# Will this change to a Trainium2 kernel pass its check?

The kernel runs 3 model parts in a row (fnetl, yuan, dsdec) on the 8 cores of one Trainium2 chip. It is written with Tile and Bass and kept as a source tree under src/, which a build step joins into one file. The check builds it, runs it in the instruction-level simulator with the race detector on, and compares the outputs with a reference. The source before the change passes.

## The change

~~~diff
--- a/src/common/exchange.py
+++ b/src/common/exchange.py
@@ -29,30 +29,35 @@
             yield
             assert not self.sems, f"{len(self.sems)} sends are missing"
             self.opened = None
-    def send(self, *parts):
+    def send(self, *parts, also=()):
         if not self.opened:
             with self.over(*(part.dst for part in parts)):
-                self._send(parts)
+                self._send(parts, also)
         else:
-            self._send(parts)
+            self._send(parts, also)
         self.tc.no_sync_barrier()
-    def _send(self, parts):
-        cc, waits = self.opened, []
-        for part in parts:
-            arrived = self.sems.pop(0)
-            if part.slot:
-                self._to_root(cc, arrived, part)
-            else:
-                waits.append((part, arrived, cc.remote_dma_broadcast_einops(part.dst, part.src, remote_sem=arrived, **part.form)))
-        for part, arrived, step in waits:
-            cc.wait_inc(arrived, step, acquire=[part.dst])
-    def _to_root(self, cc, arrived, part):
+    def _send(self, parts, also):
+        cc, parts = self.opened, [(part, self.sems.pop(0)) for part in parts]
+        rooted = [(part, arrived) for part, arrived in parts if part.slot]
+        steps = [
+            (part, arrived, cc.remote_dma_broadcast_einops(part.dst, part.src, remote_sem=arrived, **part.form))
+            for part, arrived in parts
+            if not part.slot
+        ]
+        for part, arrived, step in steps:
+            cc.wait_inc(arrived, step, acquire=[part.dst, *also], block_collective=bool(rooted))
+            also = ()
+        if rooted:
+            self._to_root(cc, rooted)
+    def _to_root(self, cc, parts):
         for arm in self.tc.SwitchCoreId([mybir.EngineType.Pool], n=ARMS):
             rank, root = place_of(arm)
             engines = get_dma_mask_from_physical(int(arm), root.phys)
-            cc.remote_dma(part.slot(rank), part.src, remote_sem=arrived, pid=root.pnc, routing_id=root.rid, dma_engine_mask=engines)
+            for part, arrived in parts:
+                cc.remote_dma(part.slot(rank), part.src, remote_sem=arrived, pid=root.pnc, routing_id=root.rid, dma_engine_mask=engines)
             if rank == 0:
-                cc.wait_inc(arrived, sum(masks_to_root(arm)), acquire=[part.dst])
+                for part, arrived in parts:
+                    cc.wait_inc(arrived, sum(masks_to_root(arm)), acquire=[part.dst])
     def on_root(self, engines):
         for arm in self.tc.SwitchCoreId(engines, n=ARMS):
             if place_of(arm)[0] == 0:
--- a/src/common/plan.py
+++ b/src/common/plan.py
@@ -93,7 +93,8 @@
     "SG": ("W9", 0, (128, 2, 320), bf),
     "Y1T0": ("W8", 0, (128, 8, 40), bf),
     "Y1T1": ("W8", 640, (128, 8, 40), bf),
-    "Y1G": ("B", 0, (40, 8, 2, 1024), bf),
+    "Y1G0": ("D", 0, (40, 8, 1024), bf),
+    "Y1G1": ("B", 0, (40, 8, 1024), bf),
     "Y1R0": ("W11", 0, (128, 1024), bf),
     "Y1R1": ("W11", 2048, (128, 1024), bf),
     "XM": ("W11", 0, (128, 16, 24), bf),
@@ -139,6 +140,6 @@
     "MX3": ("W13", 2112, (128, 2, 24), bf),
     "LNT": ("W13", 2208, (128, 5, 3), bf),
     "PD": ("W13", 2240, (128, 3), bf),
-    "LNB": ("D", 14592, (128, 512), bf),
+    "LNB": ("W13", 64, (3, 512), bf),
 }
 
--- a/src/dsdec/stage_ffn.py
+++ b/src/dsdec/stage_ffn.py
@@ -31,7 +31,6 @@
                 nc.scalar.preload_act_table(ACTF.Silu)
                 act.hold(nc.vector, known)
                 dve.tick(nc.vector.tensor_copy(a["X4"][:], x4))
-                pe.hold(nc.sync)
             if m % 3 == 2:
                 full.append(pe.tick(ins))
         dve.chain()
--- a/src/schedule.py
+++ b/src/schedule.py
@@ -25,11 +25,13 @@
     yuan(kit)
     dsdec(kit)
     assert not kit.stream.pending, kit.stream.pending[0].key
-def gather_halves(kit, name, *more):
-    kit.exchange.send(*(gather(flat(kit.arena[f"{name}{part}"]), kit.arena[f"IN{part}"][:]) for part in range(2)), *more)
+def gather_halves(kit, name, *more, also=()):
+    halves = (gather(flat(kit.arena[f"{name}{part}"]), kit.arena[f"IN{part}"][:]) for part in range(2))
+    kit.exchange.send(*halves, *more, also=also)
 def scatter_parts(kit):
     kit.exchange.send(*(scatter(kit.arena[f"OUT{part}"][:], kit.arena[f"SUM{part}"][:]) for part in range(2)))
 def store(kit, out, rows):
+    out = out.rearrange("(r p) f -> p r f", r=8)
     for _ in kit.exchange.on_root([mybir.EngineType.SP]):
         kit.nc.sync.dma_start(out, rows)
 def fnetl(kit):
@@ -44,11 +46,11 @@
     prepare.turn_angles(kit, (0, 1))
     prepare.zero_short_block(kit)
     stage_attention.run(kit)
-    store(kit, kit.outs[0][:, :].rearrange("(r p) f -> p r f", r=8), a["Y0G"][:])
     with kit.exchange.over(*a.get("SUM0", "SUM1", "IN0", "IN1", "RATE")):
         scatter_parts(kit)
         yuan_norm.run(kit)
-        gather_halves(kit, "H2T", gather(a["LNR"][:, 80:120], a["RATE"][:]))
+        gather_halves(kit, "H2T", gather(a["LNR"][:, 80:120], a["RATE"][:]), also=[a["Y0G"][:]])
+    store(kit, kit.outs[0][:, :], a["Y0G"][:])
     yuan_ffn.run(kit)
     last_rows = [gather(a["P24"][:, part].rearrange("p m t -> p (m t)"), a[f"GX{part}"][:]) for part in range(2)]
     rows = [scatter(a[f"OUT{part}"][:], a[f"IN{part}"][:]) for part in range(2)]
@@ -62,16 +64,19 @@
     stage_queries.run(kit)
     send(scatter_tokens(a["QS"][:], a["GQ"][:]))
     stage_finish.run(kit, 0)
-    stage_attend.run(kit)
-    send(*(scatter_rows(a["CTX"][32 * b : 32 * b + 16, :], a["GC"][8 * b : 8 * b + 8]) for b in range(3)))
+    rows = [to_root(a[f"Y1R{h}"][:40, :], a[f"Y1G{h}"][:], lambda r, h=h: a[f"Y1G{h}"][:, r, :]) for h in range(2)]
+    contexts = [scatter_rows(a["CTX"][32 * b : 32 * b + 16, :], a["GC"][8 * b : 8 * b + 8]) for b in range(3)]
+    with kit.exchange.over(a["Y1G0"], *(part.dst for part in contexts)):
+        send(rows[0])
+        stage_attend.run(kit)
+        store(kit, kit.outs[1][:, :1024], a["Y1G0"][:])
+        send(*contexts)
     stage_finish.run(kit, 1)
     stage_out.run(kit)
-    y1 = a["Y1G"]
-    rows = [to_root(a[f"Y1R{h}"][:40, :], y1[:], lambda r, h=h: y1[:, r, h, :]) for h in range(2)]
-    send(gather(flat(a["OS"]), a["GO"][:]), *rows)
+    send(gather(flat(a["OS"]), a["GO"][:]), rows[1])
+    store(kit, kit.outs[1][:, 1024:], a["Y1G1"][:])
     dsdec_ffn.run(kit)
     send(*(to_root(flat(a[f"FS{part}"]), a[f"IN{part}"][:], lambda r, part=part: a[f"IN{part}"][:, r, 0:192]) for part in range(2)))
-    store(kit, kit.outs[1][:, :].rearrange("(r p) (h f) -> p r h f", r=8, h=2), y1[:])
     dsdec_finish.run(kit)
     for part in range(2):
         cols = slice(1024 * part, 1024 * part + 1024)
~~~

## Review

The diff moves Y1G0 to region D at offset 0, Y1G1 to B and LNB to W13 at offset 64. This look at src/common/plan.py asks where the regions B, D, W11 and W13 lie and which other tiles share those bytes.

~~~text
$ cat -n src/common/plan.py | sed -n '1,80p'
1	from concourse import mybir
2	bf, f32 = mybir.dt.bfloat16, mybir.dt.float32
3	REGIONS = {
4	    "K": 7552,
5	    "A": 44032,
6	    "B": 32768,
7	    "C": 24576,
8	    "D": 16384,
9	    "F": 27648,
10	    "H": 12288,
11	    "OUT": 10240,
12	    "IN": 10240,
13	    "W1": 2560,
14	    "W2": 6144,
15	    "W6": 4864,
16	    "W7": 1280,
17	    "W8": 1280,
18	    "W9": 1664,
19	    "W11": 4096,
20	    "W12": 768,
21	    "W13": 2304,
22	}
23	PLACES = {
24	    "CB": ("K", 0, (128, 640), bf),
25	    "ONES_B": ("K", 1280, (128, 128), bf),
26	    "IDF": ("K", 1536, (128, 128), f32),
27	    "VECB": ("K", 2048, (128, 108), bf),
28	    "YGA": ("K", 2272, (128, 16), f32),
29	    "EPS": ("K", 2336, (128, 1), f32),
30	    "TURN3": ("K", 2368, (128, 2), bf),
31	    "COS2": ("K", 2400, (128, 320), bf),
32	    "SIN2": ("K", 3040, (128, 320), bf),
33	    "M3": ("K", 3680, (128, 128), bf),
34	    "STAT": ("K", 4064, (128, 64), f32),
35	    "LNR": ("K", 4320, (128, 160), f32),
36	    "GCR": ("K", 4960, (3, 512), bf),
37	    "QP": ("K", 5984, (128, 5, 3, 32), bf),
38	    "MASK": ("K", 7488, (128, 1), f32),
39	    "ZERO": ("K", 6976, (128, 256), bf),
40	    "X": ("A", 0, (128, 5, 1024), bf),
41	    "CD": ("A", 10240, (128, 8, 1024), bf),
42	    "SD": ("A", 26624, (128, 8, 1024), bf),
43	    "CT": ("C", 0, (128, 2, 640), bf),
44	    "X1R": ("C", 0, (128, 8, 80), f32),
45	    "CTT": ("C", 2560, (128, 5, 160), bf),
46	    "PT": ("C", 4160, (128, 8, 2, 80), bf),
47	    "XO": ("C", 6720, (128, 1024), bf),
48	    "TABF": ("C", 8768, (128, 512), f32),
49	    "VECR": ("C", 10816, (128, 128), bf),
50	    "CSN": ("C", 11584, (80, 2, 4, 64), bf),
51	    "Y0R": ("C", 13120, (128, 1024), bf),
52	    "H1": ("C", 15360, (128, 4, 640), bf),
53	    "WU1": ("D", 0, (128, 8, 512), bf),
54	    "WD1": ("D", 8192, (128, 4, 1024), bf),
55	    "FOLD": ("H", 0, (128, 4, 256), bf),
56	    "VS": ("W1", 0, (128, 8, 80), f32),
57	    "CV": ("W2", 0, (128, 8, 80), f32),
58	    "SQ": ("W2", 2560, (128, 8, 80), bf),
59	    "X1B0": ("W2", 3840, (128, 4, 80), bf),
60	    "X1B1": ("W2", 4480, (128, 4, 80), bf),
61	    "VB": ("W7", 0, (128, 8, 80), bf),
62	    "Y0T": ("W8", 0, (128, 8, 80), bf),
63	    "Y0G": ("F", 0, (80, 8, 1024), bf),
64	    "SUM0": ("H", 2048, (128, 8, 320), bf),
65	    "SUM1": ("H", 7168, (128, 8, 320), bf),
66	    "OUT0": ("OUT", 0, (128, 8, 320), bf),
67	    "OUT1": ("OUT", 5120, (128, 8, 320), bf),
68	    "IN0": ("IN", 0, (128, 8, 320), bf),
69	    "IN1": ("IN", 5120, (128, 8, 320), bf),
70	    "WG": ("A", 0, (128, 16, 688), bf),
71	    "WU": ("A", 22016, (128, 16, 688), bf),
72	    "WQ": ("B", 0, (128, 16, 256), bf),
73	    "WK": ("B", 8192, (128, 16, 256), bf),
74	    "WV": ("B", 16384, (128, 16, 256), bf),
75	    "WO": ("B", 24576, (128, 2, 2048), bf),
76	    "WDN": ("C", 0, (128, 6, 2048), bf),
77	    "ZN": ("W12", 0, (128, 8, 40), bf),
78	    "GZ": ("IN", 0, (128, 8, 320), bf),
79	    "GZC": ("IN", 5120, (128, 8, 320), bf),
80	    "PTT": ("D", 0, (128, 2, 3, 320), bf),
~~~

The region sizes and placements count in bytes on each partition: D holds 16384 bytes, and Y1G0 at 8 x 1024 x 2 bytes fills all of them on its 40 partitions, so it overlaps PTT (line 80) and each later D tile. This look asks which other tiles the table puts in D, B and W13, and how plan.py closes.

~~~text
$ cat -n src/common/plan.py | sed -n '81,150p'
81	    "V": ("D", 3840, (128, 3, 256), bf),
82	    "P": ("D", 5376, (128, 2, 3, 320), bf),
83	    "QK": ("D", 9216, (128, 4, 320), bf),
84	    "AB": ("D", 11776, (128, 2, 2, 320), bf),
85	    "MIX": ("D", 14336, (128, 2, 320), bf),
86	    "X2": ("W1", 0, (128, 16, 40), f32),
87	    "GT": ("W2", 0, (128, 2, 2, 320), bf),
88	    "RATE": ("W7", 0, (128, 8, 40), f32),
89	    "SQ2": ("W2", 2560, (128, 16, 40), bf),
90	    "H2T0": ("W2", 3840, (128, 8, 40), bf),
91	    "H2T1": ("W2", 4480, (128, 8, 40), bf),
92	    "HID": ("W6", 0, (128, 6, 320), bf),
93	    "SG": ("W9", 0, (128, 2, 320), bf),
94	    "Y1T0": ("W8", 0, (128, 8, 40), bf),
95	    "Y1T1": ("W8", 640, (128, 8, 40), bf),
96	    "Y1G": ("B", 0, (40, 8, 2, 1024), bf),
97	    "Y1R0": ("W11", 0, (128, 1024), bf),
98	    "Y1R1": ("W11", 2048, (128, 1024), bf),
99	    "XM": ("W11", 0, (128, 16, 24), bf),
100	    "P24": ("W7", 0, (128, 2, 8, 24), bf),
101	    "WG3": ("A", 0, (128, 16, 684), bf),
102	    "WU3": ("A", 21888, (128, 16, 684), bf),
103	    "LATT": ("B", 0, (128, 4, 3, 1024), bf),
104	    "ROTT": ("B", 24576, (128, 3, 1024), bf),
105	    "WQ3": ("D", 0, (128, 16, 384), bf),
106	    "WKV": ("D", 12288, (128, 16, 72), bf),
107	    "LAT": ("F", 0, (128, 3, 8, 512), bf),
108	    "ROT": ("F", 24576, (128, 3, 8, 64), bf),
109	    "WUK": ("H", 0, (128, 4, 256), bf),
110	    "WUV": ("H", 2048, (128, 4, 256), bf),
111	    "WUKT": ("B", 30720, (128, 2, 512), bf),
112	    "WO3": ("H", 4096, (128, 2, 2048), bf),
113	    "GX0": ("W2", 0, (128, 8, 192), bf),
114	    "GX1": ("W2", 3072, (128, 8, 192), bf),
115	    "X3T": ("W12", 0, (128, 16, 24), bf),
116	    "GO": ("OUT", 0, (128, 8, 384), bf),
117	    "X4": ("W1", 0, (128, 16, 24), f32),
118	    "DR": ("W2", 0, (128, 576), f32),
119	    "SQ3": ("W2", 2560, (128, 16, 24), bf),
120	    "H3T": ("W2", 3840, (128, 16, 24), bf),
121	    "PR": ("W6", 0, (128, 1040), bf),
122	    "PRT": ("W6", 2080, (128, 9, 96), bf),
123	    "CTX": ("W6", 3808, (128, 512), bf),
124	    "OS": ("W7", 0, (128, 16, 24), bf),
125	    "Y2T": ("W8", 0, (128, 16, 24), bf),
126	    "SG3": ("W9", 0, (128, 6, 24), bf),
127	    "GT3": ("W2", 0, (128, 2, 6, 24), f32),
128	    "FS0": ("W9", 576, (128, 8, 24), bf),
129	    "FS1": ("W9", 960, (128, 8, 24), bf),
130	    "HID3": ("W9", 1344, (128, 6, 24), bf),
131	    "Y2R0": ("W11", 0, (128, 1024), bf),
132	    "Y2R1": ("W11", 2048, (128, 1024), bf),
133	    "QS": ("OUT", 0, (24, 1224), bf),
134	    "GQ": ("OUT", 2464, (24, 1224), bf),
135	    "KT": ("W13", 0, (128, 3), bf),
136	    "GC": ("OUT", 6144, (24, 2, 512), bf),
137	    "GCT": ("W13", 1152, (128, 2, 4, 24), bf),
138	    "QB": ("W13", 1920, (128, 4, 24), bf),
139	    "MX3": ("W13", 2112, (128, 2, 24), bf),
140	    "LNT": ("W13", 2208, (128, 5, 3), bf),
141	    "PD": ("W13", 2240, (128, 3), bf),
142	    "LNB": ("D", 14592, (128, 512), bf),
143	}
~~~

Y1G0 fills D on its 40 partitions, so the order of stages decides which D tiles are live. This look at src/schedule.py asks in what order the stages, sends and stores run around Y1G0, Y1G1, Y0G and LNB.

~~~text
$ cat -n src/schedule.py | sed -n '1,80p'
1	from concourse import mybir
2	from src.common.exchange import gather, scatter, scatter_rows, scatter_tokens, to_root
3	from src.common.kit import Kit
4	from src.dsdec import config as dsdec_config
5	from src.dsdec import loads as dsdec_loads
6	from src.dsdec import stage_attend, stage_cache, stage_enter, stage_out, stage_queries
7	from src.dsdec import stage_ffn as dsdec_ffn
8	from src.dsdec import stage_finish as dsdec_finish
9	from src.fnetl import config as fnetl_config
10	from src.fnetl import loads as fnetl_loads
11	from src.fnetl import stage_ffn, stage_norm, stage_rows
12	from src.yuan import config as yuan_config
13	from src.yuan import loads as yuan_loads
14	from src.yuan import prepare, stage_attention, stage_finish
15	from src.yuan import stage_ffn as yuan_ffn
16	from src.yuan import stage_norm as yuan_norm
17	def spec():
18	    return {**fnetl_config.SPEC, **yuan_config.SPEC, **dsdec_config.SPEC}
19	def flat(t):
20	    return t[:].rearrange("p m t -> p (m t)")
21	def run(tc, ins, outs):
22	    kit = Kit(tc, ins, outs)
23	    kit.stream.plan(fnetl_loads.plan(kit), yuan_loads.plan(kit), dsdec_loads.plan(kit))
24	    fnetl(kit)
25	    yuan(kit)
26	    dsdec(kit)
27	    assert not kit.stream.pending, kit.stream.pending[0].key
28	def gather_halves(kit, name, *more):
29	    kit.exchange.send(*(gather(flat(kit.arena[f"{name}{part}"]), kit.arena[f"IN{part}"][:]) for part in range(2)), *more)
30	def scatter_parts(kit):
31	    kit.exchange.send(*(scatter(kit.arena[f"OUT{part}"][:], kit.arena[f"SUM{part}"][:]) for part in range(2)))
32	def store(kit, out, rows):
33	    for _ in kit.exchange.on_root([mybir.EngineType.SP]):
34	        kit.nc.sync.dma_start(out, rows)
35	def fnetl(kit):
36	    stage_rows.run(kit, kit.nc.scalar.partition_id())
37	    gather_halves(kit, "X1B")
38	    stage_ffn.run(kit)
39	    scatter_parts(kit)
40	    stage_norm.run(kit)
41	def yuan(kit):
42	    a, send = kit.arena, kit.exchange.send
43	    send(gather(flat(a["ZN"]), a["GZ"][:]), to_root(a["Y0R"][:80, :], a["Y0G"][:], lambda r: a["Y0G"][:, r, :]))
44	    prepare.turn_angles(kit, (0, 1))
45	    prepare.zero_short_block(kit)
46	    stage_attention.run(kit)
47	    store(kit, kit.outs[0][:, :].rearrange("(r p) f -> p r f", r=8), a["Y0G"][:])
48	    with kit.exchange.over(*a.get("SUM0", "SUM1", "IN0", "IN1", "RATE")):
49	        scatter_parts(kit)
50	        yuan_norm.run(kit)
51	        gather_halves(kit, "H2T", gather(a["LNR"][:, 80:120], a["RATE"][:]))
52	    yuan_ffn.run(kit)
53	    last_rows = [gather(a["P24"][:, part].rearrange("p m t -> p (m t)"), a[f"GX{part}"][:]) for part in range(2)]
54	    rows = [scatter(a[f"OUT{part}"][:], a[f"IN{part}"][:]) for part in range(2)]
55	    send(*last_rows, *rows)
56	def dsdec(kit):
57	    nc, a, send = kit.nc, kit.arena, kit.exchange.send
58	    stage_cache.prepare_weights(kit)
59	    stage_cache.turn_sequence(kit, 1)
60	    stage_cache.turn_sequence(kit, 2)
61	    stage_enter.run(kit)
62	    stage_queries.run(kit)
63	    send(scatter_tokens(a["QS"][:], a["GQ"][:]))
64	    stage_finish.run(kit, 0)
65	    stage_attend.run(kit)
66	    send(*(scatter_rows(a["CTX"][32 * b : 32 * b + 16, :], a["GC"][8 * b : 8 * b + 8]) for b in range(3)))
67	    stage_finish.run(kit, 1)
68	    stage_out.run(kit)
69	    y1 = a["Y1G"]
70	    rows = [to_root(a[f"Y1R{h}"][:40, :], y1[:], lambda r, h=h: y1[:, r, h, :]) for h in range(2)]
71	    send(gather(flat(a["OS"]), a["GO"][:]), *rows)
72	    dsdec_ffn.run(kit)
73	    send(*(to_root(flat(a[f"FS{part}"]), a[f"IN{part}"][:], lambda r, part=part: a[f"IN{part}"][:, r, 0:192]) for part in range(2)))
74	    store(kit, kit.outs[1][:, :].rearrange("(r p) (h f) -> p r h f", r=8, h=2), y1[:])
75	    dsdec_finish.run(kit)
76	    for part in range(2):
77	        cols = slice(1024 * part, 1024 * part + 1024)
78	        nc.sync.dma_start(kit.outs[2][:, cols], a[f"Y2R{part}"][:24, :])
~~~

The placement table showed D, B and W13 as shared regions but no users. This look asks which lines of src name LNB, LNT, PTT, Y1R, Y1G, CTX, Y0G, RATE, MX3, on_root, SwitchCoreId, no_sync or pe.hold.

~~~text
$ grep -rnE '"(LNB|PTT|Y1R|Y1G|CTX|Y0G|RATE|LNT|MX3)|on_root|pe\.hold|f"Y1R|SwitchCoreId|no_sync' src
src/schedule.py:33:    for _ in kit.exchange.on_root([mybir.EngineType.SP]):
src/schedule.py:43:    send(gather(flat(a["ZN"]), a["GZ"][:]), to_root(a["Y0R"][:80, :], a["Y0G"][:], lambda r: a["Y0G"][:, r, :]))
src/schedule.py:47:    store(kit, kit.outs[0][:, :].rearrange("(r p) f -> p r f", r=8), a["Y0G"][:])
src/schedule.py:48:    with kit.exchange.over(*a.get("SUM0", "SUM1", "IN0", "IN1", "RATE")):
src/schedule.py:51:        gather_halves(kit, "H2T", gather(a["LNR"][:, 80:120], a["RATE"][:]))
src/schedule.py:66:    send(*(scatter_rows(a["CTX"][32 * b : 32 * b + 16, :], a["GC"][8 * b : 8 * b + 8]) for b in range(3)))
src/schedule.py:69:    y1 = a["Y1G"]
src/schedule.py:70:    rows = [to_root(a[f"Y1R{h}"][:40, :], y1[:], lambda r, h=h: y1[:, r, h, :]) for h in range(2)]
src/common/evacuate.py:16:            pe.hold(engine, count)
src/common/norm.py:24:    pe.hold(nc.scalar, full[0])
src/common/norm.py:27:    pe.hold(nc.vector, full[1])
src/common/norm.py:33:    pe.hold(nc.vector, pe.tick(column_sum(kit, sums[0], half(vb, 1), first=False)))
src/common/norm.py:41:    pe.hold(nc.scalar, pe.tick(ins))
src/common/constants.py:55:    pe.hold(nc.vector, pe.tick(nc.tensor.transpose(turned, a["VECR"][:ROWS, :], a["CB"][:ROWS, :ROWS])))
src/common/plan.py:63:    "Y0G": ("F", 0, (80, 8, 1024), bf),
src/common/plan.py:80:    "PTT": ("D", 0, (128, 2, 3, 320), bf),
src/common/plan.py:88:    "RATE": ("W7", 0, (128, 8, 40), f32),
src/common/plan.py:96:    "Y1G": ("B", 0, (40, 8, 2, 1024), bf),
src/common/plan.py:97:    "Y1R0": ("W11", 0, (128, 1024), bf),
src/common/plan.py:98:    "Y1R1": ("W11", 2048, (128, 1024), bf),
src/common/plan.py:123:    "CTX": ("W6", 3808, (128, 512), bf),
src/common/plan.py:139:    "MX3": ("W13", 2112, (128, 2, 24), bf),
src/common/plan.py:140:    "LNT": ("W13", 2208, (128, 5, 3), bf),
src/common/plan.py:142:    "LNB": ("D", 14592, (128, 512), bf),
src/common/exchange.py:38:        self.tc.no_sync_barrier()
src/common/exchange.py:50:        for arm in self.tc.SwitchCoreId([mybir.EngineType.Pool], n=ARMS):
src/common/exchange.py:56:    def on_root(self, engines):
src/common/exchange.py:57:        for arm in self.tc.SwitchCoreId(engines, n=ARMS):
src/fnetl/stage_ffn.py:24:    pe.hold(nc.vector, pe.tick(ins))
src/fnetl/stage_ffn.py:42:                pe.hold(nc.scalar, pe.tick(ins))
src/fnetl/stage_ffn.py:66:        pe.hold(nc.scalar, full)
src/fnetl/stage_ffn.py:68:        pe.hold(nc.vector, full)
src/fnetl/dft.py:16:    pe.hold(nc.vector, pe.tick(ins))
src/fnetl/dft.py:36:        pe.hold(engine, count)
src/fnetl/stage_norm.py:34:        pe.hold(nc.scalar, pe.tick(ins))
src/dsdec/stage_enter.py:12:            pe.hold(engine, pe.tick(ins))
src/dsdec/stage_out.py:11:        pe.hold(nc.vector, pe.tick(ins))
src/dsdec/stage_out.py:19:        pe.hold(nc.vector, pe.tick(ins))
src/dsdec/stage_out.py:20:        dve.hold(nc.tensor, dve.tick(nc.vector.tensor_copy(a["MX3"][:], mixed)))
src/dsdec/stage_out.py:24:                ins = nc.tensor.matmul(out[:, m, :], a["WO3"][:, head, cols(m)], a["MX3"][:, head, :], start=head == 0, stop=head == 1)
(97 lines in all)
~~~

The schedule shows over() around SUM0, SUM1, IN0, IN1 and RATE only, and plan.py puts QK, MIX, V, WQ3 and WKV in D beside Y1G0; the grep cut its list, so LNB's users are still open. This look at src/common/exchange.py asks what over(), the sems and the Pool waits do for tiles such as Y0G.

~~~text
$ cat -n src/common/exchange.py | sed -n '1,78p'
1	from contextlib import contextmanager
2	from typing import NamedTuple
3	from concourse import mybir
4	from concourse.libnrt import PhysicalAddress, get_dma_mask_from_physical, logical_to_physical_core_id
5	CORES = [list(range(8))]
6	ARMS = 128
7	class Part(NamedTuple):
8	    src: object
9	    dst: object
10	    form: dict
11	    slot: object = None
12	def gather(src, dst):
13	    return Part(src, dst, dict(repeat="R p f -> S p R f"))
14	def scatter(src, dst):
15	    return Part(src, dst, dict(rearrange="R p S f -> S p R f"))
16	def scatter_tokens(src, dst):
17	    return Part(src, dst, dict(rearrange="R (S b) c -> S (b R) c"))
18	def scatter_rows(src, dst):
19	    return Part(src, dst, dict(rearrange="R (S h) c -> S R h c"))
20	def to_root(src, dst, slot):
21	    return Part(src, dst, {}, slot)
22	class Exchange:
23	    def __init__(self, tc):
24	        self.tc, self.opened, self.sems = tc, None, []
25	    @contextmanager
26	    def over(self, *outs):
27	        with self.tc.collective(replica_groups=CORES, shared_outs=[out[:] for out in outs], sems=len(outs)) as cc:
28	            self.opened, self.sems = cc, list(cc.sems)
29	            yield
30	            assert not self.sems, f"{len(self.sems)} sends are missing"
31	            self.opened = None
32	    def send(self, *parts):
33	        if not self.opened:
34	            with self.over(*(part.dst for part in parts)):
35	                self._send(parts)
36	        else:
37	            self._send(parts)
38	        self.tc.no_sync_barrier()
39	    def _send(self, parts):
40	        cc, waits = self.opened, []
41	        for part in parts:
42	            arrived = self.sems.pop(0)
43	            if part.slot:
44	                self._to_root(cc, arrived, part)
45	            else:
46	                waits.append((part, arrived, cc.remote_dma_broadcast_einops(part.dst, part.src, remote_sem=arrived, **part.form)))
47	        for part, arrived, step in waits:
48	            cc.wait_inc(arrived, step, acquire=[part.dst])
49	    def _to_root(self, cc, arrived, part):
50	        for arm in self.tc.SwitchCoreId([mybir.EngineType.Pool], n=ARMS):
51	            rank, root = place_of(arm)
52	            engines = get_dma_mask_from_physical(int(arm), root.phys)
53	            cc.remote_dma(part.slot(rank), part.src, remote_sem=arrived, pid=root.pnc, routing_id=root.rid, dma_engine_mask=engines)
54	            if rank == 0:
55	                cc.wait_inc(arrived, sum(masks_to_root(arm)), acquire=[part.dst])
56	    def on_root(self, engines):
57	        for arm in self.tc.SwitchCoreId(engines, n=ARMS):
58	            if place_of(arm)[0] == 0:
59	                yield arm
60	def place_of(arm):
61	    rank = arm.logical % 8
62	    return rank, PhysicalAddress.from_phys(logical_to_physical_core_id(arm.logical - rank, arm.node_id_4))
63	def masks_to_root(arm):
64	    cores = [logical_to_physical_core_id(arm.logical + r, arm.node_id_4) for r in range(8)]
65	    return [get_dma_mask_from_physical(core, int(arm)).bit_count() for core in cores]
~~~

exchange.py lines 39 to 55 show the root wait of the old code inside the first loop, before the broadcast waits; in the diff the root waits come after them, and the broadcast wait passes block_collective and can acquire extra tiles; lines 26 to 31 do not show what over() orders. This look asks where lib/concourse defines collective, wait_inc and block_collective.

~~~text
$ grep -rnE 'block_collective|def (wait_inc|collective|no_sync_barrier|remote_dma|remote_dma_broadcast_einops)\b|shared_outs' lib/concourse
(library or docs, not printed)
~~~

The grep pointed to lib/concourse/tile.py lines 727 to 806 for wait_inc and to lines 607 to 679 for the collective's rules. This look asks what acquire and block_collective do to the execution of the wait and to later sends on a semaphore slot.

~~~text
$ cat -n lib/concourse/tile.py | sed -n '729,808p'
(library or docs, not printed)
~~~

tile.py lines 737 to 773 showed that, on a slot that is not kept, a wait without block_collective executes nothing itself while this core's later accesses of its acquired buffers wait for the arrivals, and that one with block_collective executes as a Pool wait; where arms announce different totals on a slot, the join pads the others up to the largest. This look asks where in src/dsdec the moved or overlapping tiles of D, W13, F and W11 appear.

~~~text
$ grep -rnE 'LNB|LNT"|"(PR|CTX|GC|KT|GCT|QB|XM|WKV|WQ3|LAT|ROT|Y0R|PD)"|Y1[TR]|advance|class (Arena|Stream)|def (get|tile|take|release)' src/dsdec
src/dsdec/stage_out.py:10:                ins = nc.tensor.transpose(turned[:, head, k, :], a["GC"][:, head, cols(k)], a["CB"][:B, :B])
src/dsdec/stage_out.py:12:        dve.hold(nc.tensor, dve.tick(nc.vector.tensor_copy(a["GCT"][:], turned)))
src/dsdec/stage_out.py:16:                latents = a["GCT"][:, head, k, :].rearrange("p (b r) -> p r b", b=3)
src/dsdec/stage_out.py:29:        s.ends(pe, *a.get("CB", "GC", "GCT", "WUV", "WO3", "MX3"))
src/dsdec/stage_out.py:30:        s.ends(dve, *a.get("GCT", "MX3"))
src/dsdec/stage_cache.py:33:        s.ends(pe, *a.get("WUK", "LAT", "ROT", "CB"))
src/dsdec/stage_cache.py:40:        tiles = [a["LAT"][:, b, t, cols(k)] for t in range(TILES)]
src/dsdec/stage_cache.py:42:    return jobs + [(a["ROTT"][:64, b, :], [a["ROT"][:, b, t, :] for t in range(TILES)], 64)]
src/dsdec/stage_cache.py:48:        s.ends(pe, *a.get("LAT", "ROT", "CB"))
src/dsdec/stage_attend.py:39:            ins = nc.tensor.matmul(out, a["QP"][:rows, k, b, :], a["LNT"][:rows, k, b : b + 1], start=k == 0, stop=k == KC)
src/dsdec/stage_attend.py:55:        ins = nc.scalar.activation(a["PR"][:ROWS, cols], bank, ACTF.Exp, bias=low, accum_out=total[:, i : i + 1])
src/dsdec/stage_attend.py:61:    fresh = dve.tick(nc.vector.tensor_scalar_mul(a["PD"][:ROWS, :], a["CB"][:ROWS, BLOCKS : BLOCKS + 3], a["PR"][:ROWS, 1024:1025]))
src/dsdec/stage_attend.py:72:            ins = nc.tensor.transpose(turned[:, ROWS * t : ROWS * t + ROWS], a["PR"][:ROWS, at : at + 128], ident[:ROWS, :ROWS])
src/dsdec/stage_attend.py:79:    pe.hold(nc.vector, pe.tick(nc.tensor.transpose(last, a["PD"][:ROWS, :], ident[:ROWS, :ROWS])))
src/dsdec/stage_attend.py:88:                p, lat = prt[:, t, 32 * b : 32 * b + 32], a["LAT"][:, b, t, :]
src/dsdec/stage_attend.py:90:                p, lat = prt[:MINE, t, 32 * b : 32 * b + 32], a["LNB"][:MINE, :]
src/dsdec/stage_attend.py:110:        act.tick(nc.scalar.mul(a["CTX"][:ROWS, :], a.bank(6, 512, rows=ROWS), rate))
src/dsdec/stage_attend.py:111:        s.ends(act, a["CTX"])
src/dsdec/stage_attend.py:113:        s.ends(pe, *a.get("QP", "LATT", "ROTT", "GQ", "CB", "LNB", "M3", "KT", "LNT", "PR", "PD", "PRT", "LAT"))
src/dsdec/stage_attend.py:114:        s.ends(act, *a.get("QP", "DR", "STAT", "EPS", "PR", "PRT"))
src/dsdec/stage_attend.py:115:        s.ends(dve, *a.get("QP", "KT", "LNB", "GCR", "LNT", "STAT", "PR", "PD", "PRT", "CB"))
src/dsdec/loads.py:8:        out += [Load("LAT", a["LAT"], a["LAT"][:, b, t : t + 4], whole[:, t : t + 4]) for t in (0, 4)]
src/dsdec/loads.py:10:    return out + [Load("ROT", a["ROT"], a["ROT"][:], rot)]
src/dsdec/loads.py:21:    out += layout.load(kit, "WQ3", "dsdec_w_q") + layout.load(kit, "WKV", "dsdec_w_kv")
src/dsdec/stage_queries.py:15:                w = a["WQ3"][:, k, first : first + count]
src/dsdec/stage_queries.py:22:        nc.vector.tensor_tensor(a["QB"][:, 0:2, :], heads[:, 0:2, :], norm.over(rate, 2), MULT)
src/dsdec/stage_queries.py:23:        raw = dve.tick(nc.vector.tensor_tensor(a["QB"][:64, 2:4, :], heads[:64, 2:4, :], norm.over(rate[:64], 2), MULT))
src/dsdec/stage_queries.py:26:            ins = nc.tensor.matmul(down, h[:, k, :], a["WKV"][:, k, :], start=k == 0, stop=k == KD - 1)
src/dsdec/stage_queries.py:34:            ins = nc.tensor.matmul(latent, a["QB"][:, head, :], a["WUKT"][:, head, :], start=True, stop=True)
src/dsdec/stage_queries.py:41:            ins = nc.tensor.matmul(turned[:, head, :], a["QB"][:64, 2 + head, :], a["M3"][:64, 0:64], start=True, stop=True)
src/dsdec/stage_queries.py:47:        s.ends(pe, *a.get("SQ3", "ONES_B", "H3T", "WQ3", "WKV", "WUKT", "QB", "M3"))
src/dsdec/stage_queries.py:49:        s.ends(dve, *a.get("X3T", "H3T", "LNR", "VECB", "QB"))
src/dsdec/new_token.py:24:        ins = nc.vector.scalar_tensor_tensor(a["LNB"][:MINE, at], piece, rate, a["GCR"][:, at], ALU.mult, ALU.mult)
src/dsdec/new_token.py:31:    return dve.tick(nc.vector.tensor_copy(a["KT"][:64, :], out[:, 7:B:8]))
src/dsdec/new_token.py:37:        nc.tensor.transpose(out[:, 4 * k : 4 * k + 3], a["LNB"][:MINE, cols(k)], a["CB"][:MINE, :MINE])
src/dsdec/new_token.py:39:    ins = nc.tensor.matmul(key, a["M3"][:64, 0:64], a["KT"][:64, :], start=True, stop=True)
src/dsdec/new_token.py:41:    nc.vector.tensor_copy(a["LNT"][:, 0:KC, :], out.rearrange("p (k b) -> p k b", b=4)[:, :, 0:3])
src/dsdec/new_token.py:42:    return dve.tick(nc.vector.tensor_copy(a["LNT"][:64, KC, :], key))
~~~

The grep shows LNB written and read on its first MINE partitions in stage_attend.py line 90 and new_token.py lines 24 and 37, LAT read at stage_attend.py line 88, and s.ends closing tiles. This look asks how hold, tick, chain, ends, the arena and the load stream are written in src/common.

~~~text
$ grep -rnE 'def |class |critical|enter_context|tile_pool|release|wait_ge|dma_start|\.free|pending|yield|no_sync|then_inc' src/common
src/common/evacuate.py:2:def by_receiver(kit, s, blocks, banks, product, *, per_part, tokens, after_part=None):
src/common/norm.py:4:def over(ap, blocks):
src/common/norm.py:6:def along(ap, tokens):
src/common/norm.py:8:def column_sum(kit, total, src, *, first=True, last=True):
src/common/norm.py:13:def inverse_rms(kit, total, tokens, width, rows=128):
src/common/norm.py:19:def centered(kit, full, banks, sums, gain, width=1024, tokens=80):
src/common/section.py:1:class Section:
src/common/section.py:2:    def __init__(self, kit, name):
src/common/section.py:4:        self.guard = kit.tc.tile_critical(name=name, done=self.done)
src/common/section.py:5:    def __enter__(self):
src/common/section.py:13:    def ends(self, line, *tensors):
src/common/section.py:15:    def ends_all(self, *lines):
src/common/section.py:18:    def at(self, sem, value, tensors):
src/common/section.py:20:    def last(self):
src/common/section.py:26:    def __exit__(self, *exc):
src/common/kit.py:6:class Kit:
src/common/kit.py:7:    def __init__(self, tc, ins, outs):
src/common/kit.py:18:    def section(self, name):
src/common/kit.py:20:    def warm(self, s, bank, microseconds):
src/common/arena.py:5:class Arena:
src/common/arena.py:6:    def __init__(self, nc):
src/common/arena.py:18:    def __getitem__(self, name):
src/common/arena.py:28:    def get(self, *names):
src/common/arena.py:30:    def bank(self, i, cols, *, rows=128, at=0, dtype=mybir.dt.float32):
src/common/lines.py:1:class Line:
src/common/lines.py:2:    def __init__(self, tc, engine, name):
src/common/lines.py:6:    def tick(self, instruction):
src/common/lines.py:7:        instruction.then_inc(self.sem, 1)
src/common/lines.py:10:    def hold(self, engine, count=None):
src/common/lines.py:11:        engine.wait_ge(self.sem, self.n if count is None else count)
src/common/lines.py:12:    def chain(self):
src/common/lines.py:13:        self.engine.wait_ge(self.sem, self.n)
src/common/stream.py:5:def kilobytes(load):
src/common/stream.py:6:    return load.dst.free_nbytes() / 1024
src/common/stream.py:7:class Stream:
src/common/stream.py:8:    def __init__(self, tc):
src/common/stream.py:14:        self.pending, self.tickets = [], {}
src/common/stream.py:16:    def enter(self, section):
src/common/stream.py:18:    def plan(self, *lists):
src/common/stream.py:20:            self.pending += loads
(83 lines in all)
~~~

The grep shows that stages run as tile_critical sections (section.py line 4), that tick and hold are semaphore calls, and that stream.py has an enter per section. This look at src/common/stream.py asks when a load such as LAT, whose region F is shared with Y0G, may be issued relative to the store that now stands after yuan_norm.

~~~text
$ cat -n src/common/stream.py | sed -n '1,75p'
1	from collections import namedtuple
2	RING = 12
3	Load = namedtuple("Load", "key target dst src")
4	Ticket = namedtuple("Ticket", "section sem value")
5	def kilobytes(load):
6	    return load.dst.free_nbytes() / 1024
7	class Stream:
8	    def __init__(self, tc):
9	        self.nc = tc.nc
10	        self.sems = [tc.alloc_semaphore(f"stream_{i}") for i in range(RING)]
11	        self.counts = [0] * RING
12	        self.turn = 0
13	        self.section = None
14	        self.pending, self.tickets = [], {}
15	        self.side, self.side_count = tc.alloc_semaphore("stream_side"), 0
16	    def enter(self, section):
17	        self.section, self.counts, self.side_count = section, [0] * RING, 0
18	    def plan(self, *lists):
19	        for loads in lists:
20	            self.pending += loads
21	    def feed(self, size=None, *, until=None, after=None):
22	        if after:
23	            after[0].hold(self.nc.sync, after[1])
24	        if until:
25	            size = sum(map(kilobytes, self.pending[: 1 + max(i for i, x in enumerate(self.pending) if x.key == until)]))
26	        while self.pending and size >= kilobytes(self.pending[0]) - 0.01:
27	            load = self.pending.pop(0)
28	            size -= kilobytes(load)
29	            self.start(load)
30	    def aside(self, engine, loads):
31	        for load in loads:
32	            engine.dma_start(load.dst, load.src).then_inc(self.side, 16)
33	        self.side_count += 16 * len(loads)
34	        for load in loads:
35	            self.section.at(self.side, self.side_count, (load.target,))
36	            self.tickets[load.key] = [Ticket(self.section, self.side, self.side_count)]
37	    def start(self, load):
38	        engine = self.nc.sync
39	        i = self.turn % RING
40	        self.turn += 1
41	        if self.counts[i]:
42	            engine.wait_ge(self.sems[i], self.counts[i])
43	        engine.dma_start(load.dst, load.src).then_inc(self.sems[i], 16)
44	        self.counts[i] += 16
45	        self.section.at(self.sems[i], self.counts[i], (load.target,))
46	        self.tickets.setdefault(load.key, []).append(Ticket(self.section, self.sems[i], self.counts[i]))
47	    def hold(self, engine, *keys):
48	        for ticket in (t for key in keys for t in self.tickets[key]):
49	            if ticket.section is self.section:
50	                engine.wait_ge(ticket.sem, ticket.value)
~~~

stream.py lines 21 to 46 show that feed starts pending loads on nc.sync in their order, up to the size fed, while aside starts the loads it is given on the engine it is given. This look asks where feed and aside are called, with which sizes, in relation to yuan_norm, which decides whether F (LAT, ROT) or D (WQ3, WKV) is loaded before the moved stores.

~~~text
$ grep -rnE 'feed\(|aside\(|^    out \+=|nc\.sync|Load\("LAT|plan\(kit\)|def done|self\.done|ends_all\(self|return tensors|load\(kit|MINE =' src
src/schedule.py:23:    kit.stream.plan(fnetl_loads.plan(kit), yuan_loads.plan(kit), dsdec_loads.plan(kit))
src/schedule.py:34:        kit.nc.sync.dma_start(out, rows)
src/schedule.py:78:        nc.sync.dma_start(kit.outs[2][:, cols], a[f"Y2R{part}"][:24, :])
src/common/section.py:3:        self.kit, self.done = kit, {}
src/common/section.py:4:        self.guard = kit.tc.tile_critical(name=name, done=self.done)
src/common/section.py:15:    def ends_all(self, *lines):
src/common/section.py:19:        self.done.setdefault((sem, value), []).extend(t[:] for t in tensors)
src/common/section.py:27:        listed = {t.name for tensors in self.done.values() for t in tensors}
src/common/section.py:31:            assert exc[0] or not line.n or (line.sem, line.n) in self.done, "last() is missing"
src/common/stream.py:21:    def feed(self, size=None, *, until=None, after=None):
src/common/stream.py:23:            after[0].hold(self.nc.sync, after[1])
src/common/stream.py:30:    def aside(self, engine, loads):
src/common/stream.py:38:        engine = self.nc.sync
src/common/constants.py:42:    kit.stream.aside(engine, loads + extra)
src/common/layout.py:4:def load(kit, place, name, pieces=1):
src/fnetl/stage_rows.py:14:        kit.stream.feed(until="WD1")
src/fnetl/stage_ffn.py:83:        kit.stream.feed(until="CSN", after=(pe, 3))
src/fnetl/loads.py:4:def plan(kit):
src/fnetl/loads.py:16:    out += [tables] + layout.load(kit, "WU1", "fnetl_w_m0up", 2)
src/fnetl/loads.py:17:    return out + layout.load(kit, "WD1", "fnetl_w_m0down", 2)
src/fnetl/stage_norm.py:15:        kit.stream.feed(16, after=(pe, full[1]))
src/dsdec/stage_enter.py:17:        kit.stream.feed(32.5, after=(pe, pe.n))
src/dsdec/config.py:2:MINE = B // 8
src/dsdec/stage_ffn.py:34:                pe.hold(nc.sync)
src/dsdec/stage_attend.py:99:        kit.stream.feed(until="WD3", after=(pe, pe.n))
src/dsdec/loads.py:8:        out += [Load("LAT", a["LAT"], a["LAT"][:, b, t : t + 4], whole[:, t : t + 4]) for t in (0, 4)]
src/dsdec/loads.py:18:def plan(kit):
src/dsdec/loads.py:20:    out += [latent(kit, "WUK", "dsdec_w_uk"), latent(kit, "WUV", "dsdec_w_uv")]
src/dsdec/loads.py:21:    out += layout.load(kit, "WQ3", "dsdec_w_q") + layout.load(kit, "WKV", "dsdec_w_kv")
src/dsdec/loads.py:24:    out += [Load("WO3", a["WO3"], a["WO3"][:, h, :], src[128 * h : 128 * h + 128, :]) for h in range(2)]
src/dsdec/loads.py:25:    gate, up = layout.load(kit, "WG3", "dsdec_w_gate", 4), layout.load(kit, "WU3", "dsdec_w_up", 4)
src/dsdec/loads.py:29:    out += [Load("WD3", wd, wd[:, k, :], src[128 * k : 128 * k + 128, :]) for k in range(5)]
src/yuan/stage_ffn.py:30:                kit.stream.feed(until="WO3", after=(pe, pe.tick(ins)))
src/yuan/stage_ffn.py:51:        kit.stream.feed(10.8, after=(pe, full))
src/yuan/stage_attention.py:10:        kit.stream.feed(until="WU", after=(pe, 2))
src/yuan/loads.py:10:def plan(kit):
src/yuan/loads.py:13:        out += layout.load(kit, place, name)
src/yuan/loads.py:14:    out += layout.load(kit, "WO", "yuan_w_o") + angles(kit)
src/yuan/loads.py:15:    gate, up = layout.load(kit, "WG", "yuan_w_gate", 4), layout.load(kit, "WU", "yuan_w_up", 4)
src/yuan/loads.py:19:    out += [Load("WDN", wd, wd[:, k, :], src[128 * k : 128 * k + 128, :]) for k in range(5)]
~~~

The grep shows dsdec loads fed only from yuan/stage_ffn.py lines 30 and 51, dsdec/stage_enter.py line 17 and stage_attend.py line 99, with LAT's load past the moved Y0G store, and no feed in dsdec/stage_ffn.py. This look asks what the libraries say when a second wait acquires a buffer already acquired, as also= does for Y0G.

~~~text
$ grep -rnE '(acquire|announc|marker|arrival|remote_wait_inc).*(again|second|twice|earlier|previous|replac|supersed|both|another|transitiv|inherit|latest|two )' lib/concourse
(library or docs, not printed)
~~~

The last grep did not show what a second acquire does; schedule.py lines 70 and 71 with exchange.py line 55 show the old code acquiring all of Y1G on two slots before one store. Still open: the body of stage_attend.py, the target of WD3, and the purpose of the hold at dsdec/stage_ffn.py line 34. Does the changed kernel pass the check?

## Verdict

1. The change splits Y1G, sends and stores its first half around stage_attend, moves LNB, delays the Y0G store and makes Pool wait for gathers before root sends.
2. Memory: Y1G0 fills D, 16384 bytes. WQ3 and WKV are closed for pe at stage_queries.py line 47, before the new collective. LNB leaves D for W13 bytes 64 to 1088, between KT (0 to 6) and GCT (from 1152). Its accesses at new_token.py lines 24 and 37 and stage_attend.py line 90 use MINE partitions, which is 24 // 8 = 3.
3. Y0G shares F with LAT and ROT. Pending loads start in feed calls; yuan/stage_ffn.py line 30 is the first after the moved store, so the store still precedes LAT.
4. Blocking wait: each core issues its gather before the wait, and the root sends use other slots, so no peer needs them first (tile.py lines 771 to 773). No cycle was found.
5. Second acquire of Y0G: the risk that weighs most. The root wait stays at exchange.py line 55. The old code acquired Y1G on two slots before one store and passed, so both counts are likely kept; the library lines were not read.
6. The removed hold on nc.sync: the grep shows no feed in dsdec/stage_ffn.py, so sync likely has no work there. Its purpose and WD3's target (loads.py line 29) remain open, weighed as small. The verdict is that it passes.

Forecast: passes.

## The check

~~~text
tile_stack_fnetl_yuan_dsdec.py: 41 modules, 1846 lines
Relative error of output 0 in the simulator: 2.731e-03
Relative error of output 1 in the simulator: 6.372e-03
Relative error of output 2 in the simulator: 7.368e-03
1 passed
~~~

## What the pass rests on

The check passed, so the hazards named did not fire on this run, though that does not show why. The buffer choice that weighs most is LNB's place, since Y1G0 fills all 16384 bytes of D while stage_attend runs. What happens when LNB goes back to D at offset 14592 in its new shape of 3 partitions, with all else unchanged?

LNB's move to W13 keeps stage_attend's writes (new_token.py line 24) away from Y1G0, which is sent before that stage and stored after it. With LNB at D offset 14592, its 1024 bytes lie inside Y1G0's 16384 on partitions 0 to 2. The acquire likely makes LNB's write follow the arrivals on the root, so the write replaces received rows. The store of Y1G0 would then read bytes last written through LNB, and the check on reads should report a potential conflict.

~~~diff
--- a/src/common/plan.py
+++ b/src/common/plan.py
@@ -140,6 +140,6 @@
     "MX3": ("W13", 2112, (128, 2, 24), bf),
     "LNT": ("W13", 2208, (128, 5, 3), bf),
     "PD": ("W13", 2240, (128, 3), bf),
-    "LNB": ("W13", 64, (3, 512), bf),
+    "LNB": ("D", 14592, (3, 512), bf),
 }
 
~~~

Bad read: on the root core, likely worker 1, the store of Y1G0 to output 1 should read bytes last written through LNB, likely reported as potentially conflicting. The build likely accepts the kernel, and no deadlock is expected.

~~~text
tile_stack_fnetl_yuan_dsdec.py: 41 modules, 1846 lines
E   concourse.bass_interp.WorkerFailure: Worker process crashed during simulation: 1 (exit code 1)
E   Worker 1 raised RuntimeError: Attempt to read data for sbuf tensor timed_kernel/Y1G0_2817 (id: 101) accessed memory that's potentially conflicting with
E     - timed_kernel/LNB_3007 (debug: Some(OpDebugInfo(OpDebugInfoData { op_name: None, tensorizer_id: None, filename: Some("tile_stack_fnetl_yuan_dsdec.py"), lineno: Some(245), bass_funcname: Some("common_arena__Arena.__getitem__"), kernel_name: Some("test_tile_stack_fnetl_yuan_dsdec:timed_kernel"), 
E    [len(self.mem_ids) = 126]
E   caused by RuntimeError: in instruction I-3167: OpDebugInfo(OpDebugInfoData { op_name: None, tensorizer_id: None, filename: Some("tile_stack_fnetl_yuan_dsdec.py"), lineno: Some(1793), bass_funcname: Some("schedule__store"), kernel_name: Some("test_tile_stack_fnetl_yuan_dsdec:timed_kernel"), 
1 failed
~~~

## Why

In src/common/plan.py, Y1G0 takes all 16384 bytes of D. The changed src/schedule.py sends it before stage_attend and stores it after, while new_token.py line 24 writes LNB for that stage. The change moves LNB to W13 at byte 64, and that version passed. With LNB alone put back in D at 14592, worker 1 failed: the read of Y1G0 in schedule.py's store met bytes potentially conflicting with LNB. The runs isolate this placement, not the second acquire of Y0G, the blocking waits, the later Y0G store or the removed pe.hold(nc.sync).

In these runs, the store of output 1 held where LNB lay outside the received tile's bytes, and failed where LNB lay inside Y1G0 and was written between its send and its store.

Read before the verdict: src/common/plan.py:1-80, src/common/plan.py:81-150, src/schedule.py:1-80, src/common/exchange.py:1-78, lib/concourse/tile.py:729-808, src/common/stream.py:1-75.
